# Will this change to a Trainium2 kernel pass its check?

The kernel runs 3 model parts in a row (vith, stable3, phimoe) on the 8 cores of one Trainium2 chip. It is written with Tile and Bass and kept as a source tree under src/, which a build step joins into one file. The check builds it, runs it in the instruction-level simulator with the race detector on, and compares the outputs with a reference. The source before the change passes.

## The change

~~~diff
--- a/src/common/sections.py
+++ b/src/common/sections.py
@@ -4,10 +4,7 @@
         "qkT P w_o w_up w_down own b_o b_down xo got mix mT h2 h2T x1 all2 hid0 hid1 part0 part1 part2 inbox y0 n1 nT row3 "
         "bcol rows4 angles raw3 w3 tmp3 alln hn w_o3 gates gates_f chosen chosen_b count route pick pick_g back gates_all "
         "chosen_all w_gate0 w_gate1 w_gate1b w_upm cs sn P3a0 P3a1 P3b0 P3b1 part3 y1 qkT3 qk3 v3 mix3 inbox3 mT3 rot turn "
-        "w_dn_b w_dn_a h hall y1b hid_rows sg hid4 hxT yx backs0 backs1 res inbox4 "
-    ).split(),
-    "phimoe_down": (
-        "backs0 backs1 inbox4 res y2 eye w_upm "
+        "w_dn_b w_dn_a h hall y1b hid_rows sg hid4 hxT yx backs0 backs1 res inbox4 y2 "
     ).split(),
 }
 def finished(k, name, a, d):
--- a/src/phimoe/finish.py
+++ b/src/phimoe/finish.py
@@ -14,6 +14,7 @@
     if i == 0:
         pe.wait_ge(s.r_b, 2 * GAIN)
         pe.wait_ge(s.r_m, GAIN)
+        dve.wait_ge(s.r_res, GAIN)
     pe.wait_ge(s.d_free, max(d - 1, 0))
     for r in range(8):
         op = pe.matmul(out, (T.backs0, T.backs1)[i][:, r, :], T.inbox4[:, r, :], start=r == 0, stop=r == 7)
--- a/src/phimoe/further.py
+++ b/src/phimoe/further.py
@@ -1,4 +1,3 @@
-import concourse.bass as bass
 from concourse.kernels.custom_comms import collective
 from src.common.softmax import multiply
 from src.common.types import ALL, BF, FN, OP
@@ -28,20 +27,24 @@
             multiply(k, experts.back_pieces(k, slot, i, c))
             sums = T.part4[:, i, c * 1024 : c * 1024 + 1024].rearrange("p (u n) -> p u n", u=2)
             k.dve.tensor_tensor(sums, slot[:], sums, OP.add)
-def add(k):
+def add(k, y2, out):
     nc, T = k.nc, k.t
     part, total = (nc.dram_tensor(n, [256, 2048], BF) for n in ("further_part", "further_total"))
     nc.sync.dma_start(out=part.rearrange("(i p) n -> p i n", i=2), in_=T.part4[:])
     collective(k.tc, "AllReduce", OP.add, ALL, ins=[part[:, :]], outs=[total[:, :]])
-    nc.sync.dma_start(out=T.extra[:], in_=total.rearrange("(i p) n -> p i n", i=2)[:, :, bass.ds(k.pid * 256, 256)])
-    k.dve.tensor_tensor(T.res[:], T.res[:], T.extra[:], OP.add)
-def passes(k, count, n=1):
+    for i in range(2):
+        rows = slice(128 * i, 128 * i + 128)
+        nc.sync.dma_start(out=T.part4[:, i], in_=total[rows, :])
+        nc.sync.dma_start(out=T.extra[:], in_=y2[i][:, :])
+        k.dve.tensor_tensor(T.extra[:], T.extra[:], T.part4[:, i], OP.add)
+        nc.sync.dma_start(out=out[rows, :], in_=T.extra[:], cond=k.pid == 0)
+def passes(k, count, y2, out, n=1):
     with k.tc.If(count > n * SLOTS, preferred_fallthrough_block=False):
         if n == 1:
             k.dve.memset(k.t.part4[:], 0.0)
         one(k)
         if n < PASSES - 1:
-            passes(k, count, n + 1)
+            passes(k, count, y2, out, n + 1)
         if n == 1:
-            add(k)
+            add(k, y2, out)
 
--- a/src/phimoe/order.py
+++ b/src/phimoe/order.py
@@ -4,21 +4,21 @@
 def first_pass(k, a, d, y1b):
     experts.clear(k)
     a, d = experts.gather(k, a, d)
-    a = held = experts.gates(k, a, d)
-    for h in range(2):
-        a = stable3_finish.fold_rows(k, 1, h, a)
-    stable3_finish.send_second(k, y1b, a)
-    d = experts.hidden(k, d, held)
+    a = experts.gates(k, a, d)
+    d = experts.hidden(k, d, a)
     warm.keep_d(k, d, some(k), 3)
     a = experts.units(k, a, d)
     warm.keep_d(k, d, some(k), 3)
     a, d = experts.down(k, a, d)
     finish.send_experts(k, a, d)
+    for h in range(2):
+        a = stable3_finish.fold_rows(k, 1, h, a)
+    stable3_finish.send_second(k, y1b, a)
     return a, d
 def some(k):
     return k.t.w_upm[:, 0].rearrange("p b n -> p (b n)")[:, :512]
 def output(k, a, d, y2):
-    warm.keep_d(k, d, some(k), 12)
+    warm.keep_d(k, d, some(k), 14)
     for i in range(2):
         d = finish.combine(k, i, d)
         finish.send_output(k, i, d, y2)
--- a/src/phimoe/plan.py
+++ b/src/phimoe/plan.py
@@ -33,8 +33,8 @@
     "y2": (199552, (128, 2, 256), BF, 8, 9),
     "part4": (143360, (128, 2, 2048), BF, 8, 9),
     "yx2": (151552, (128, 2048), BF, 8, 9),
-    "extra": (155648, (128, 2, 256), BF, 8, 9),
-    "back2": (156672, (128, 256), BF, 8, 9),
+    "extra": (155648, (128, 2048), BF, 8, 9),
+    "back2": (159744, (128, 256), BF, 8, 9),
 }
 EARLY = ["g_p", "b_p", "gates", "gates_all"]
 FIRST = [f"gate0{i}" for i in range(PIECES)] + [f"gate1{i}" for i in range(PIECES - 2)]
--- a/src/schedule.py
+++ b/src/schedule.py
@@ -1,4 +1,4 @@
-from src.common.exchange import GAIN, PAIR_GAIN, SENT
+from src.common.exchange import PAIR_GAIN, SENT
 from src.common.sections import finished
 from src.common.types import BF
 from src.phimoe import further
@@ -8,7 +8,7 @@
 def settle(k):
     s, pool = k.s, k.pool
     vith_sends = (s.t_mix, 1), (s.t_h2, 3), (s.t_n, 2), (s.t_p0, 2), (s.t_p1, 2), (s.t_p2, 2)
-    other_sends = (s.t_q0, 4), (s.t_q1, 4), (s.t_h, 1), (s.t_m, 1), (s.t_y, 7), (s.t_cr, 3), (s.hello, 1)
+    other_sends = (s.t_q0, 4), (s.t_q1, 4), (s.t_h, 1), (s.t_m, 1), (s.t_y, 9), (s.t_cr, 3), (s.hello, 1)
     for sem, n in vith_sends + other_sends:
         pool.wait_ge(sem, SENT * n)
 def store(k, out, src):
@@ -16,37 +16,34 @@
 def store_rows(k, out, rows):
     store(k, out.rearrange("(a b) n -> b a n", b=16), rows[:, :].rearrange("(a b) n -> b a n", b=16))
 def run(k):
-    tc, nc, s, outs, counted = k.tc, k.nc, k.s, k.outs, k.t.count
+    tc, nc, s, outs = k.tc, k.nc, k.s, k.outs
     y0 = nc.dram_tensor("y0_all", [768, 1280], BF, addr_space="Shared")
+    y1 = [nc.dram_tensor(f"y1_{g}", [256, 2560], BF, addr_space="Shared") for g in range(2)]
     y2 = [nc.dram_tensor(f"y2_{i}", [128, 2048], BF, addr_space="Shared") for i in range(2)]
-    y1, y1b = (nc.dram_tensor(n, [256, 2560], BF, addr_space="Shared") for n in ("y1_first", "y1_second"))
-    done = {(s.r_y00, PAIR_GAIN): [y0[:, :]], (s.r_y01, PAIR_GAIN): [y0[:, :]], (s.r_res, GAIN): [k.t.res[:]]}
-    done |= {(s.r_y10, PAIR_GAIN): [y1[:, :]], (s.r_y11, PAIR_GAIN): [y1b[:, :]]}
-    done |= {(s.t_m, SENT): [y1[:, :], y1b[:, :]]}
+    done = {(s.r_y00, PAIR_GAIN): [y0[:, :]], (s.r_y01, PAIR_GAIN): [y0[:, :]]}
+    done |= {(s.r_y10, PAIR_GAIN): [y1[0][:, :]], (s.r_y11, PAIR_GAIN): [y1[1][:, :]]}
+    done |= {(s.t_m, SENT): [y[:, :] for y in y1]}
+    done |= {(s.r_y20, PAIR_GAIN): [y2[0][:, :]], (s.r_y21, PAIR_GAIN): [y2[1][:, :]]}
     with tc.tile_critical(name="main", done=done):
         a, d = vith.front(k)
         a, d = vith.attention(k, a, d)
         a, d = vith.owner(k, a, d)
         a, d = vith.mlp_groups(k, a, d)
         a, d = stable3.first(k, a, d, y0)
-        a, d = stable3.second(k, a, d, y1)
+        a, d = stable3.second(k, a, d, y1[0])
         k.sp.wait_ge(s.t_q1, 4 * SENT)
-        a, d = phimoe.first_pass(k, a, d, y1b)
+        a, d = phimoe.first_pass(k, a, d, y1[1])
+        a, d = phimoe.output(k, a, d, y2)
         settle(k)
         done |= finished(k, "main", a, d)
     store_rows(k, outs[0], y0)
-    store_rows(k, outs[1][:256, :], y1)
-    (count,) = nc.values_load_multi_w_load_instructions(
-        counted[0:1, 0:1], min_val=0, max_val=256, skip_runtime_bounds_check_because="a count of 256 tokens", bass_reorder=False
-    )[1]
-    further.passes(k, count)
-    store_rows(k, outs[1][256:, :], y1b)
-    done = {(s.r_y20, PAIR_GAIN): [y2[0][:, :]], (s.r_y21, PAIR_GAIN): [y2[1][:, :]]}
-    with tc.tile_critical(name="phimoe_down", done=done):
-        a, d = phimoe.output(k, 0, 0, y2)
-        k.pool.wait_ge(s.t_y, 9 * SENT)
-        done |= finished(k, "phimoe_down", a, d)
+    for g in range(2):
+        store_rows(k, outs[1][256 * g : 256 * g + 256, :], y1[g])
     for i in range(2):
         store_rows(k, outs[2][128 * i : 128 * i + 128, :], y2[i])
+    (count,) = nc.values_load_multi_w_load_instructions(
+        k.t.count[0:1, 0:1], min_val=0, max_val=256, skip_runtime_bounds_check_because="a count of 256 tokens", bass_reorder=False
+    )[1]
+    further.passes(k, count, y2, outs[2])
     k.close.close()
 
~~~

## Review

The change merges the phimoe_down section into main, moves fold_rows and send_second after send_experts, and enlarges the tile extra. What does src/phimoe/plan.py place at which offsets, and what do the numbers 8 and 9 stand for?

~~~text
$ cat -n src/phimoe/plan.py | sed -n '1,80p'
1	from concourse import mybir
2	from src.common.types import BF, F32
3	from src.phimoe.config import PIECES
4	TENSORS = {
5	    "gates": (8352, (128, 2, 2), BF, 0, 8),
6	    "gates_all": (8896, (128, 2, 16), BF, 0, 8),
7	    "chosen_all": (8960, (128, 2, 16), BF, 4, 8),
8	    "gates_f": (11808, (128, 4), F32, 4, 8),
9	    "chosen": (11840, (128, 4), F32, 4, 8),
10	    "chosen_b": (11872, (128, 4), BF, 4, 8),
11	    "count": (11904, (128, 1), mybir.dt.int32, 4, 8),
12	    "route": (11936, (128, 72), F32, 4, 8),
13	    "pick": (12224, (128, 2, 128), BF, 4, 8),
14	    "pick_g": (12736, (128, 2, 128), BF, 4, 8),
15	    "back": (13248, (128, 256), BF, 4, 8),
16	    "w_gate0": (75776, (128, 16, 448), BF, 3, 8),
17	    "w_gate1": (90112, (128, 12, 448), BF, 3, 8),
18	    "w_gate1b": (100864, (128, 4, 448), BF, 4, 8),
19	    "w_upm": (104448, (128, 2, 16, 448), BF, 4, 8),
20	    "w_dn_b": (62720, (128, 3, 2048), BF, 7, 8),
21	    "w_dn_a": (31744, (128, 4, 2048), BF, 8, 8),
22	    "h": (58624, (64, 2048), BF, 7, 7),
23	    "hall": (190336, (128, 2, 2048), BF, 7, 8),
24	    "hid_rows": (4768, (128, 512), BF, 8, 8),
25	    "sg": (48128, (128, 448), F32, 8, 8),
26	    "hid4": (29696, (128, 4, 128), BF, 8, 8),
27	    "hxT": (25600, (128, 16, 128), BF, 8, 8),
28	    "yx": (165376, (128, 2048), BF, 9, 9),
29	    "backs0": (50944, (128, 8, 128), BF, 6, 9),
30	    "backs1": (162816, (128, 8, 128), BF, 6, 9),
31	    "inbox4": (200576, (128, 8, 256), BF, 8, 9),
32	    "res": (198528, (128, 2, 256), BF, 7, 9),
33	    "y2": (199552, (128, 2, 256), BF, 8, 9),
34	    "part4": (143360, (128, 2, 2048), BF, 8, 9),
35	    "yx2": (151552, (128, 2048), BF, 8, 9),
36	    "extra": (155648, (128, 2, 256), BF, 8, 9),
37	    "back2": (156672, (128, 256), BF, 8, 9),
38	}
39	EARLY = ["g_p", "b_p", "gates", "gates_all"]
40	FIRST = [f"gate0{i}" for i in range(PIECES)] + [f"gate1{i}" for i in range(PIECES - 2)]
41	MIDDLE = [f"gate1{i}" for i in range(PIECES - 2, PIECES)] + [f"up{x}{i}" for i in range(2) for x in range(2)]
42	MIDDLE_B = [f"up{x}{i}" for i in range(2, PIECES) for x in range(2)]
43	LATE_B = [f"dn1{j}" for j in range(3)]
44	LATE_A = [f"dn0{j}{h}" for j in range(3) for h in range(2)] + ["dn03", "dn13"]
~~~

The plan puts extra at 155648 with back2 moved from 156672 to 159744, and the two numbers look like first and last phases. Hazards to settle: bytes near 160256, the merged section's missing s.r_res hold, the t_y count, and the order of sends. Which files does src/ hold?

~~~text
$ wc -l src/*
    1 src/NAME
  206 src/build.py
   26 src/common/arena.py
   48 src/common/consts.py
   12 src/common/exchange.py
    7 src/common/flip.py
   19 src/common/fold.py
   12 src/common/kernel.py
   21 src/common/norm.py
   16 src/common/sections.py
   20 src/common/sems.py
   38 src/common/softmax.py
   11 src/common/stream.py
    5 src/common/types.py
   11 src/common/warm.py
   13 src/main.py
    5 src/phimoe/config.py
  113 src/phimoe/experts.py
   27 src/phimoe/finish.py
   46 src/phimoe/further.py
   54 src/phimoe/load.py
   14 src/phimoe/norm.py
   25 src/phimoe/order.py
   44 src/phimoe/plan.py
   62 src/phimoe/route.py
   51 src/schedule.py
   39 src/stable3/attend.py
    1 src/stable3/config.py
   27 src/stable3/finish.py
   21 src/stable3/load.py
  110 src/stable3/order.py
   45 src/stable3/out_proj.py
   32 src/stable3/plan.py
   77 src/stable3/qkv.py
   35 src/stable3/weights.py
   29 src/vith/attend.py
    3 src/vith/config.py
   24 src/vith/embed.py
   40 src/vith/finish.py
   43 src/vith/load.py
   55 src/vith/mlp.py
   45 src/vith/norm2.py
  155 src/vith/order.py
   47 src/vith/out_proj.py
   41 src/vith/plan.py
   36 src/vith/prep.py
   32 src/vith/qkv.py
 1844 total
~~~

The old schedule restarts output with a and d at 0 in the section phimoe_down, and holds s.r_res at the end of main. Which semaphores does src/phimoe/finish.py wait on and raise, and with what values?

~~~text
$ cat -n src/phimoe/finish.py | sed -n '1,27p'
1	from src.common.exchange import GAIN, push
2	from src.common.types import OP
3	from src.phimoe.config import ROWS
4	def send_input(k, after_a):
5	    k.pool.wait_ge(k.s.a_free, after_a)
6	    push(k, k.t.res[:], k.t.y1[ROWS, :2048], k.s.r_res, k.s.t_y, rearrange="R (i p) (S n) -> S (R p) i n", sizes={"i": 2, "S": 8})
7	def send_experts(k, after_a, after_d):
8	    k.pool.wait_ge(k.s.a_free, after_a)
9	    k.pool.wait_ge(k.s.d_free, after_d)
10	    push(k, k.t.inbox4[:], k.t.yx[:], k.s.r_m, k.s.t_m, rearrange="R p (S n) -> S p R n", sizes={"S": 8})
11	def combine(k, i, d):
12	    s, T, pe, dve = k.s, k.t, k.pe, k.dve
13	    out = k.pd[d % 2][:, 0, :256]
14	    if i == 0:
15	        pe.wait_ge(s.r_b, 2 * GAIN)
16	        pe.wait_ge(s.r_m, GAIN)
17	    pe.wait_ge(s.d_free, max(d - 1, 0))
18	    for r in range(8):
19	        op = pe.matmul(out, (T.backs0, T.backs1)[i][:, r, :], T.inbox4[:, r, :], start=r == 0, stop=r == 7)
20	    op.then_inc(s.d_full, 1)
21	    dve.wait_ge(s.d_full, d + 1)
22	    dve.tensor_tensor(T.y2[:, i], out, T.res[:, i], OP.add).then_inc(s.d_free, 1)
23	    return d + 1
24	def send_output(k, i, after_d, y2):
25	    k.pool.wait_ge(k.s.d_free, after_d)
26	    dst = y2[i][:, :].rearrange("p (r n) -> p r n", r=8)
27	    push(k, dst, k.t.y2[:, i], (k.s.r_y20, k.s.r_y21)[i], k.s.t_y, repeat="R p n -> S p R n")
~~~

The offsets in the plan need an allocator to become memory. How does src/common/arena.py place a tile with its two phase numbers, and does it check overlaps?

~~~text
$ cat -n src/common/arena.py | sed -n '1,26p'
1	from concourse import mybir
2	from src.common.consts import TENSORS as CONSTS
3	from src.phimoe.plan import TENSORS as PHIMOE
4	from src.stable3.plan import TENSORS as STABLE3
5	from src.vith.plan import TENSORS as VITH
6	BASE, END = 16640, 229344
7	TABLE = {**CONSTS, **VITH, **STABLE3, **PHIMOE}
8	def size(shape, dtype):
9	    n = mybir.dt.size(dtype)
10	    for d in shape[1:]:
11	        n *= d
12	    return n
13	def check_plan():
14	    rows = [(o, o + size(sh, dt), a, b, n) for n, (o, sh, dt, a, b) in TABLE.items()]
15	    for i, (lo, hi, a, b, n) in enumerate(rows):
16	        assert lo % 32 == 0 and BASE + hi <= END, (n, lo, hi)
17	        for lo2, hi2, a2, b2, m in rows[:i]:
18	            assert hi <= lo2 or hi2 <= lo or b < a2 or b2 < a, f"{n} {lo}-{hi} phases {a}-{b} and {m} {lo2}-{hi2} phases {a2}-{b2}"
19	def place(k):
20	    check_plan()
21	    nc = k.nc
22	    k.close.enter_context(nc.sbuf_tensor("arena", [128, END - BASE], mybir.dt.uint8))
23	    k.t = type("Tensors", (), {})()
24	    for name, (offset, shape, dtype, _, _) in TABLE.items():
25	        setattr(k.t, name, nc.alloc_sbuf_tensor_at(name, list(shape), dtype, offset=BASE + offset))
26	    k.pa, k.pd = ([nc.alloc_psum_tensor(f"{r}{i}", [128, 2, 512], mybir.dt.float32) for i in range(2)] for r in ("pa", "pd"))
~~~

The schedule calls output after first_pass in the new text. What does src/phimoe/order.py order, on which counters?

~~~text
$ cat -n src/phimoe/order.py | sed -n '1,25p'
1	from src.common import warm
2	from src.phimoe import experts, finish
3	from src.stable3 import finish as stable3_finish
4	def first_pass(k, a, d, y1b):
5	    experts.clear(k)
6	    a, d = experts.gather(k, a, d)
7	    a = held = experts.gates(k, a, d)
8	    for h in range(2):
9	        a = stable3_finish.fold_rows(k, 1, h, a)
10	    stable3_finish.send_second(k, y1b, a)
11	    d = experts.hidden(k, d, held)
12	    warm.keep_d(k, d, some(k), 3)
13	    a = experts.units(k, a, d)
14	    warm.keep_d(k, d, some(k), 3)
15	    a, d = experts.down(k, a, d)
16	    finish.send_experts(k, a, d)
17	    return a, d
18	def some(k):
19	    return k.t.w_upm[:, 0].rearrange("p b n -> p (b n)")[:, :512]
20	def output(k, a, d, y2):
21	    warm.keep_d(k, d, some(k), 12)
22	    for i in range(2):
23	        d = finish.combine(k, i, d)
24	        finish.send_output(k, i, d, y2)
25	    return a, d
~~~

The move of fold_rows and send_second concerns src/stable3/finish.py. Which tiles and semaphores do these functions use, and on which engines?

~~~text
$ cat -n src/stable3/finish.py | sed -n '1,27p'
1	from src.common.exchange import GAIN, credit, push
2	from src.common.fold import chunk, sums
3	def fold_rows(k, g, h, a):
4	    s, T, pe, act, rows, slot = k.s, k.t, k.pe, k.act, slice(32 + 32 * g, 64 + 32 * g), k.pa[a % 2]
5	    pe.wait_ge((s.r_in2, s.r_in3)[h], 2 * GAIN * (g + 1))
6	    pe.wait_ge(s.a_free, max(a - 1, 0))
7	    sums(k, slot, T.inbox3, 1280 * h, 320, last=False)
8	    for c in range(4):
9	        op = pe.matmul(slot[chunk(c), 0, :320], T.eye[:96, rows], T.y0[:, 320 * c : 320 * c + 320], start=False, stop=True)
10	    op.then_inc(s.a_full, 1)
11	    act.wait_ge(s.a_full, a + 1)
12	    for c in range(4):
13	        lo = 1280 * h + 320 * c
14	        op = act.copy((T.y1, T.y1b)[g][rows, lo : lo + 320], slot[chunk(c), 0, :320])
15	    op.then_inc(s.a_free, 1)
16	    return a + 1
17	def give_credit(k, after_a):
18	    k.pool.wait_ge(k.s.a_free, after_a)
19	    credit(k, k.s.cr2)
20	def send_first(k, y1, after_a):
21	    k.pool.wait_ge(k.s.a_free, after_a)
22	    dst = y1[:, :].rearrange("(i r p) n -> i r p n", i=2, r=8)
23	    push(k, dst, k.t.y1[32:64, :], k.s.r_y10, k.s.t_y, repeat="R (i p) n -> S i R p n", sizes={"i": 2})
24	def send_second(k, y1, after_a):
25	    k.pool.wait_ge(k.s.a_free, after_a)
26	    dst = y1[:, :].rearrange("(i r p) n -> i r p n", i=2, r=8)
27	    push(k, dst, k.t.y1b[64:96, :], k.s.r_y11, k.s.t_y, repeat="R (i p) n -> S i R p n", sizes={"i": 2})
~~~

The lines showed that fold_rows reads inbox3, eye and y0 and writes y1b rows 64 to 96. The tile yx holds 165376 to 169472 in phase 9 alone. What does src/stable3/plan.py place there for inbox3 and y1b?

~~~text
$ cat -n src/stable3/plan.py | sed -n '1,32p'
1	from src.common.types import BF, F32
2	TENSORS = {
3	    "row3": (9856, (128, 2, 480), BF, 2, 7),
4	    "bcol": (11776, (128, 20, 32), BF, 0, 2),
5	    "cs": (15616, (128, 4, 20), BF, 0, 7),
6	    "sn": (15776, (128, 4, 20), BF, 0, 7),
7	    "angles": (15936, (128, 2, 4, 10), BF, 0, 7),
8	    "raw3": (101376, (128, 3, 2, 10, 320), BF, 0, 3),
9	    "w3": (31744, (128, 10, 3, 320), BF, 2, 7),
10	    "tmp3": (195456, (128, 2, 960), F32, 2, 3),
11	    "alln": (190336, (128, 2, 8, 10, 32), BF, 4, 6),
12	    "hn": (200576, (128, 10, 512), BF, 4, 7),
13	    "w_o3": (16384, (128, 3, 2560), BF, 5, 7),
14	    "P3a0": (53504, (128, 2, 384), BF, 5, 7),
15	    "P3a1": (55040, (128, 2, 384), BF, 5, 7),
16	    "P3b0": (56576, (128, 2, 512), BF, 5, 7),
17	    "P3b1": (186496, (128, 2, 512), BF, 6, 7),
18	    "qkT3": (133120, (128, 8, 512), BF, 5, 7),
19	    "qk3": (141312, (128, 4, 8, 128), BF, 5, 7),
20	    "v3": (149504, (128, 4, 4, 81), BF, 5, 7),
21	    "part3": (152576, (128, 2, 2560), BF, 6, 7),
22	    "y1": (178816, (96, 2560), BF, 7, 9),
23	    "y1b": (20480, (96, 2560), BF, 8, 8),
24	    "mix3": (4768, (128, 4, 384), BF, 4, 7),
25	    "inbox3": (165376, (128, 2, 2560), BF, 5, 8),
26	    "mT3": (175616, (128, 2, 3, 128), BF, 5, 7),
27	    "rot": (210816, (128, 2, 8, 20), F32, 5, 7),
28	    "turn": (2848, (128, 2, 8, 20), F32, 5, 7),
29	}
30	SMALL = ["g_s", "b_s", "cos", "sin"]
31	EARLY = ["q0", "q1", "k0", "k1", "v0", "v1"]
32	LATE = ["w_o30", "w_o31", "w_o32"]
~~~

What does src/phimoe/experts.py do from line 77 on, in hidden, units and down, and which counters order yx?

~~~text
$ cat -n src/phimoe/experts.py | sed -n '77,113p'
77	def gates(k, a, d):
78	    s, T, pe, act, slot = k.s, k.t, k.pe, k.act, k.pa[a % 2]
79	    landed(k, "up17")
80	    for q, (free, n) in enumerate(((s.a_free, a - 1), (s.d_free, d - 1), (s.a_free, a), (s.d_free, d))):
81	        pe.wait_ge(free, n)
82	        op = multiply(k, unit_pieces(k, slot, "gate", range(4 * q, 4 * q + 4)))
83	    op.then_inc(s.a_full, 1)
84	    act.wait_ge(s.a_full, a + 1)
85	    act.activation(T.sg[:], slot[:, 0, :UNITS], FN.Silu).then_inc(s.a_free, 1)
86	    return a + 1
87	def hidden(k, d, after_a):
88	    s, T, pe, dve = k.s, k.t, k.pe, k.dve
89	    pe.wait_ge(s.d_free, max(d - 1, 0))
90	    multiply(k, unit_pieces(k, k.pd[d % 2], "up")).then_inc(s.d_full, 1)
91	    dve.wait_ge(s.a_free, after_a)
92	    dve.wait_ge(s.d_full, d + 1)
93	    dve.tensor_tensor(T.hid_rows[:, :UNITS], T.sg[:], k.pd[d % 2][:, 0, :UNITS], OP.mult).then_inc(s.d_free, 1)
94	    return d + 1
95	def units(k, a, after_d):
96	    s = k.s
97	    k.pe.wait_ge(s.d_free, after_d)
98	    k.pe.wait_ge(s.a_free, max(a - 1, 0))
99	    flip_units(k, k.pa[a % 2]).then_inc(s.a_full, 1)
100	    k.act.wait_ge(s.a_full, a + 1)
101	    flipped_units(k, k.act.copy, k.pa[a % 2]).then_inc(s.a_free, 1)
102	    return a + 1
103	def down(k, a, d):
104	    landed(k, "dn13")
105	    k.pe.wait_ge(k.s.a_free, a)
106	    for c in range(4):
107	        eng, free, full, n, slot = ring(k, c, a, d)
108	        k.pe.wait_ge(free, max(n - 1, 0))
109	        multiply(k, down_pieces(k, slot, c)).then_inc(full, 1)
110	        eng.wait_ge(full, n + 1)
111	        (eng.copy if c % 2 == 0 else eng.tensor_copy)(k.t.yx[:, c * 512 : c * 512 + 512], slot[:, 0, :]).then_inc(free, 1)
112	        a, d = a + (c % 2 == 0), d + c % 2
113	    return a, d
~~~

The plan has inbox3 at 165376 with 2*2560*2 = 10240 bytes, to 175616, and yx at 165376 with 4096 bytes; down writes yx before fold_rows reads inbox3 in the new order. Which lines wait on r_in2 or r_in3, or send into inbox3?

~~~text
$ grep -rnE 'r_in|inbox3|give_credit|cr2|t_y|r_res|s\.r_b|r_m\b|t_m\b' src
src/stable3/order.py:99:            finish.give_credit(k, a)
src/stable3/plan.py:25:    "inbox3": (165376, (128, 2, 2560), BF, 5, 8),
src/stable3/finish.py:5:    pe.wait_ge((s.r_in2, s.r_in3)[h], 2 * GAIN * (g + 1))
src/stable3/finish.py:7:    sums(k, slot, T.inbox3, 1280 * h, 320, last=False)
src/stable3/finish.py:17:def give_credit(k, after_a):
src/stable3/finish.py:19:    credit(k, k.s.cr2)
src/stable3/finish.py:23:    push(k, dst, k.t.y1[32:64, :], k.s.r_y10, k.s.t_y, repeat="R (i p) n -> S i R p n", sizes={"i": 2})
src/stable3/finish.py:27:    push(k, dst, k.t.y1b[64:96, :], k.s.r_y11, k.s.t_y, repeat="R (i p) n -> S i R p n", sizes={"i": 2})
src/stable3/out_proj.py:42:        k.pool.wait_ge(s.cr2, GAIN)
src/stable3/out_proj.py:45:    scatter_tile(k, T.inbox3[:, i % 2, cols], T.part3[:, i % 2, cols], (s.r_in2, s.r_in3)[h], (s.t_q0, s.t_q1)[i % 2])
src/schedule.py:11:    other_sends = (s.t_q0, 4), (s.t_q1, 4), (s.t_h, 1), (s.t_m, 1), (s.t_y, 7), (s.t_cr, 3), (s.hello, 1)
src/schedule.py:23:    done = {(s.r_y00, PAIR_GAIN): [y0[:, :]], (s.r_y01, PAIR_GAIN): [y0[:, :]], (s.r_res, GAIN): [k.t.res[:]]}
src/schedule.py:25:    done |= {(s.t_m, SENT): [y1[:, :], y1b[:, :]]}
src/schedule.py:47:        k.pool.wait_ge(s.t_y, 9 * SENT)
src/common/sections.py:6:        "chosen_all w_gate0 w_gate1 w_gate1b w_upm cs sn P3a0 P3a1 P3b0 P3b1 part3 y1 qkT3 qk3 v3 mix3 inbox3 mT3 rot turn "
src/common/sems.py:14:    "r_in0", "r_in1", "r_in2", "r_in3", "r_m",
src/common/sems.py:15:    "r_n1", "r_n2", "r_h", "r_b", "r_res",
src/common/sems.py:17:    "t_mix", "t_h2", "t_n", "t_h", "t_y", "t_cr",
src/common/sems.py:18:    "t_p0", "t_p1", "t_p2", "t_q0", "t_q1", "t_m",
src/common/sems.py:19:    "cr0", "cr2", "hello",
src/vith/mlp.py:55:    scatter_tile(k, k.t.inbox[:, 1 - g % 2, i], room, (s.r_in0, s.r_in1)[g % 2], sent)
src/vith/order.py:120:    finish.give_credit(k, g, d)
src/vith/finish.py:13:    return fold(k, d, T.inbox[:, 1 - g % 2], 0, 320, (s.r_in0, s.r_in1)[g % 2], 2 * GAIN * (g // 2 + 1), add, out)
src/vith/finish.py:14:def give_credit(k, g, after_d):
src/vith/finish.py:21:    push(k, dst, src, (k.s.r_y00, k.s.r_y01)[u > 0], k.s.t_y, repeat="R (i p) n -> S i R p n", sizes={"i": 2 * groups})
src/phimoe/route.py:55:        push(k, backs[:], T.back[:, i * 128 : i * 128 + 128], k.s.r_b, k.s.t_y, repeat="R p n -> S p R n")
src/phimoe/finish.py:6:    push(k, k.t.res[:], k.t.y1[ROWS, :2048], k.s.r_res, k.s.t_y, rearrange="R (i p) (S n) -> S (R p) i n", sizes={"i": 2, "S": 8})
src/phimoe/finish.py:10:    push(k, k.t.inbox4[:], k.t.yx[:], k.s.r_m, k.s.t_m, rearrange="R p (S n) -> S p R n", sizes={"S": 8})
src/phimoe/finish.py:15:        pe.wait_ge(s.r_b, 2 * GAIN)
src/phimoe/finish.py:16:        pe.wait_ge(s.r_m, GAIN)
src/phimoe/finish.py:27:    push(k, dst, k.t.y2[:, i], (k.s.r_y20, k.s.r_y21)[i], k.s.t_y, repeat="R p n -> S p R n")
src/phimoe/load.py:27:    k.sp.wait_ge(k.s.r_in0, 2 * GAIN)
~~~

fold_rows goes through sums in src/common/fold.py. Which rows and columns of inbox3 does sums read?

~~~text
$ cat -n src/common/fold.py | sed -n '1,19p'
1	from src.common.types import OP
2	def chunk(c):
3	    return slice(32 * c, 32 * c + 32)
4	def sums(k, slot, inbox, lo, width, last=True):
5	    for i in range(2):
6	        for c in range(4):
7	            cols = slice(lo + c * width, lo + c * width + width)
8	            op = k.pe.matmul(slot[chunk(c), 0, :width], k.t.sel[:, i, :], inbox[:, i, cols], start=i == 0, stop=i == 1 and last)
9	    return op
10	def fold(k, d, inbox, lo, width, recv, arrivals, add, out):
11	    s, pe, dve, slot = k.s, k.pe, k.dve, k.pd[d % 2]
12	    pe.wait_ge(recv, arrivals)
13	    pe.wait_ge(s.d_free, max(d - 1, 0))
14	    sums(k, slot, inbox, lo, width).then_inc(s.d_full, 1)
15	    dve.wait_ge(s.d_full, d + 1)
16	    for c in range(4):
17	        op = dve.tensor_tensor(out(c), slot[chunk(c), 0, :width], add(c), OP.add)
18	    op.then_inc(s.d_free, 1)
19	    return d + 1
~~~

The out-projection send waits on cr2 at src/stable3/out_proj.py line 42. For which chunk does pool wait there, and which blocks of inbox3 does each send fill?

~~~text
$ cat -n src/stable3/out_proj.py | sed -n '20,45p'
20	        pe.wait_ge(s.a_free, after_a)
21	        pe.wait_ge(s.cst, 5)
22	        for w in ("w_o30", "w_o31", "w_o32"):
23	            pe.wait_ge(s.ld[N[w] % 16], 16 * (N[w] // 16 + 1))
24	    pe.wait_ge(free, max(n - 1, 0))
25	    for u in range(2):
26	        lo = c * 640 + u * 320
27	        for j in range(3):
28	            op = pe.matmul(ps[:, u, :320], T.mT3[:, i % 2, j, :], T.w_o3[:, j, lo : lo + 320], start=j == 0, stop=j == 2)
29	    op.then_inc(full, 1)
30	    eng.wait_ge(full, n + 1)
31	    if i >= 2:
32	        eng.wait_ge(sent, 2 * SENT)
33	    out = T.part3[:, i % 2, c * 640 : c * 640 + 640].rearrange("p (u n) -> p u n", u=2)
34	    (eng.copy if eng is k.act else eng.tensor_copy)(out, ps[:, :, :320]).then_inc(free, 1)
35	    return n + 1
36	def send(k, i, h, after_a, after_d):
37	    s, T = k.s, k.t
38	    cols = slice(h * 1280, h * 1280 + 1280)
39	    if i == 1 and h == 1:
40	        k.pool.wait_ge(s.hn, 4)
41	    if i == 2 and h == 0:
42	        k.pool.wait_ge(s.cr2, GAIN)
43	    k.pool.wait_ge(s.a_free, after_a)
44	    k.pool.wait_ge(s.d_free, after_d)
45	    scatter_tile(k, T.inbox3[:, i % 2, cols], T.part3[:, i % 2, cols], (s.r_in2, s.r_in3)[h], (s.t_q0, s.t_q1)[i % 2])
~~~

The plans of stable3 and phimoe are read; tiles of src/vith/plan.py alive in phases 8 and 9 may share bytes 155648 to 160256 with extra and back2. Which tiles live there, and where is y0?

~~~text
$ cat -n src/vith/plan.py | sed -n '1,41p'
1	from src.common.types import BF, F32
2	TENSORS = {
3	    "b_qkv": (2848, (1, 3, 160), BF, 0, 0),
4	    "row_qkv": (3808, (1, 3, 160), BF, 0, 0),
5	    "hT": (16384, (128, 10, 768), BF, 0, 0),
6	    "xn": (31744, (128, 2, 1280), BF, 0, 0),
7	    "w_raw": (44544, (128, 3, 10, 160), BF, 0, 0),
8	    "w_qkv": (54144, (128, 3, 10, 160), BF, 0, 0),
9	    "xs": (190336, (128, 6, 1280), BF, 0, 0),
10	    "qk": (36864, (128, 6, 4, 128), BF, 0, 1),
11	    "v": (63744, (128, 6, 2, 81), BF, 0, 1),
12	    "qkT": (65696, (128, 4, 768), BF, 0, 1),
13	    "P": (16384, (128, 2, 6, 768), BF, 1, 1),
14	    "w_o": (75776, (128, 10, 1280), BF, 0, 2),
15	    "w_up": (139776, (128, 10, 640), BF, 0, 4),
16	    "w_down": (152576, (128, 5, 1280), BF, 0, 5),
17	    "own": (165376, (96, 1280), BF, 0, 2),
18	    "b_o": (205696, (96, 1280), BF, 0, 2),
19	    "b_down": (208256, (96, 1280), BF, 0, 3),
20	    "xo": (190336, (96, 1280), F32, 1, 2),
21	    "got": (167936, (96, 8, 160), BF, 1, 2),
22	    "mix": (170496, (128, 6, 160), BF, 1, 2),
23	    "mT": (172416, (128, 10, 96), BF, 2, 2),
24	    "h2": (174336, (96, 1280), BF, 2, 2),
25	    "h2T": (176896, (128, 3, 10, 2, 16), BF, 2, 4),
26	    "x1": (178816, (96, 1280), F32, 2, 6),
27	    "all2": (16384, (128, 3, 8, 10, 2, 16), BF, 2, 4),
28	    "hid0": (50944, (128, 5, 256), BF, 3, 5),
29	    "hid1": (53504, (128, 5, 256), BF, 3, 4),
30	    "part0": (56064, (128, 1280), BF, 3, 4),
31	    "part1": (58624, (128, 1280), BF, 3, 6),
32	    "part2": (61184, (128, 1280), BF, 3, 6),
33	    "inbox": (64256, (128, 2, 2, 1280), BF, 3, 6),
34	    "y0": (183936, (96, 1280), BF, 3, 8),
35	    "n1": (186496, (96, 1280), BF, 3, 5),
36	    "nT": (189056, (128, 2, 10, 32), BF, 3, 6),
37	}
38	FIRST = ["x0", "x1", "g_a", "b_a", "w_k", "w_v", "b_k", "b_v", "x2", "x3", "x4", "x5", "b_q", "w_q"]
39	SECOND = [f"own{t}" for t in range(6)] + ["g_m", "b_m", "b_up", "b_o", "b_down"]
40	W_O = ["w_o0", "w_o1"]
41	THIRD = ["w_up", "w_down"]
~~~

The deciding question is whether yx copies in down are ordered with the landings and folds of inbox3, whose reads now come after them. Which result does the check print?

## Verdict

1. The change moves both fold_rows and send_second in first_pass behind down and send_experts, merges the output section into main, and enlarges extra.
2. Shared bytes: inbox3 is 165376 to 175616 (2*2560*2 = 10240 bytes, phases 5 to 8); yx starts at 165376, with 2048*2 = 4096 bytes, phase 9. check_plan compares declared phases, so it cannot see the new order.
3. Before: fold_rows made PE wait for r_in2 and r_in3 at 4*GAIN and read inbox3 ahead of hidden, units and down. down waits for a_free at a, so it followed the folds' ACT copies.
4. Now ACT and DVE copy into yx (experts.py line 111) with no such wait ahead of them in first_pass; remote arrivals from out_proj.py line 45 for i = 2 and 3 are awaited later. The first fold reads inbox3 columns 0 to 1280 after a_free at a-1, while ACT's copy c=2 writes columns 1024 to 1536. Nothing there orders either pair. The data would also be wrong.
5. Closed: t_y rises from 7 to 9 with two output pushes; combine gains r_res on DVE. extra ends at 159744, back2 at 160256, below backs1 at 162816; w_up and w_down end in phases 4 and 5. w_dn_a, hxT and y1b are disjoint.
6. Open: Tile's ordering of add's DRAM stores, and the wording of reports. The yx race weighs most, likely reported first as a data race.

Forecast: data race.

## The check

~~~text
tile_stack_vith_stable3_phimoe.py: 45 modules, 1682 lines
E   concourse.bass_interp.WorkerRaceCondition: Worker process crashed during simulation: 1 (exit code 1), 2 (exit code 1), 3 (exit code 1), 4 (exit code 1), 5 (exit code 1), 6 (exit code 1), 7 (exit code 1), 8 (exit code 1)
E   Worker 1 raised bass_rust.RaceCondition: Multi-core race on timed_kernel/yx_192: prior op issued by core 0, current op issued by core 0 (detected on core 0)
E   WRITE(timed_kernel/yx_192) without proper synchronization with prior op WRITE(timed_kernel/inbox3_165) that updates r_in2 to 54, but this WRITE only waited on r_in2 >= 32.
E   Prior Instruction I-2811 :  PL RemoteDMABroadcastHostgenTriggerAnt wait:S[d_free]>=57 out=[dt.bfloat16@timed_kernel/inbox3_165_set:[[5120, 128], [1, 1280]]] in=[dt.bfloat16@timed_kernel/part3_161_set:[[5120, 128], [1, 1280]]] contiguous_bytes=2560 remote_sem=128 remote_sem_name=r_in2 local_sem_update=SyncUpdate(sync_type='semaphore', id=151, ant_name='t_q0', update_mode='sem-add-imm', update_value=16, update_reg=None) src_stride_d=4194304 src_stride_i=262144 src_stride_j=0 dst_stride_s=4194304 dst_stride_i=262144 dst_stride_j=0 dim_i=16 dim_j=1 dst_shared=False cce=0 cce_dtype=0 replica_group_size=8 port_peer_only=False  layer=timed_kernel
E   Current Instruction I-3117 : ACT TensorCopy wait:S[a_full]>=105 out=[dt.bfloat16@timed_kernel/yx_192_set:[[2048, 128], [1, 512]]] in=[dt.float32@pa0_set:[[1024, 128], [1, 512]]]  update:S[a_free]++1 layer=timed_kernel
E   Prior WRITE AP: PhysicalAccessPattern(ap=[[5120, 16], [1, 1280]], offset=0, dtype=dt.bfloat16, dynamic_ap_info=None, memref='timed_kernel/inbox3_165', memsetref='timed_kernel/inbox3_165_set', shape_register=None, bass_ap=None)
E   Current WRITE AP: PhysicalAccessPattern(ap=[[2048, 128], [1, 512]], offset=0, dtype=dt.bfloat16, dynamic_ap_info=None, memref='timed_kernel/yx_192', memsetref='timed_kernel/yx_192_set', shape_register=None, bass_ap=None)
E   Shadow view of prior WRITE:102
E   Shadow view of current WRITE:1966
E   Prior Instruction Traceback:
E     File "test_sim_stack_vith_stable3_phimoe.py", line 1161, in test_tile_stack_vith_stable3_phimoe
E       _rtest()
E     File "test_sim_stack_vith_stable3_phimoe.py", line 867, in test_tile_stack_vith_stable3_phimoe
E       _ret = tile_stack_vith_stable3_phimoe_kernel(tc, ins, outs)
E     File "src/main.py:13, in tile_stack_vith_stable3_phimoe_kernel
E       schedule__run(common_kernel__open_kernel(tc, ins, outs))
E     File "src/schedule.py:33, in schedule__run
E       a, d = stable3_order__second(k, a, d, y1[0])
E     File "src/stable3/order.py:108, in stable3_order__second
E       a, d = stable3_order__pair(k, 2, a, d, qk=fold, scores=fold, weights=norm, values=send)
E     File "src/stable3/order.py:60, in stable3_order__pair
E       a, d = stable3_order__chunk(k, t, 1, a, d, flipped)
E     File "src/stable3/order.py:16, in stable3_order__chunk
E       stable3_out_proj__send(k, i, c // 2, a, d)
E     File "src/stable3/out_proj.py:45, in stable3_out_proj__send
E       common_exchange__scatter_tile(k, T.inbox3[:, i % 2, cols], T.part3[:, i % 2, cols], (s.r_in2, s.r_in3)[h], (s.t_q0, s.t_q1)[i % 2])
E     File "src/common/exchange.py:10, in common_exchange__scatter_tile
E       common_exchange__push(k, inbox, part, recv, sent, rearrange="R (S p) n -> S (R p) n")
E     File "src/common/exchange.py:8, in common_exchange__push
E       k.pool.remote_dma_broadcast_einops(dst, src, recv, sent, **pattern)
E     File "concourse/bass.py", line 830, in remote_dma_broadcast_einops
E   Current Instruction Traceback:
E     File "test_sim_stack_vith_stable3_phimoe.py", line 1161, in test_tile_stack_vith_stable3_phimoe
E       _rtest()
E     File "test_sim_stack_vith_stable3_phimoe.py", line 867, in test_tile_stack_vith_stable3_phimoe
E       _ret = tile_stack_vith_stable3_phimoe_kernel(tc, ins, outs)
E     File "src/main.py:13, in tile_stack_vith_stable3_phimoe_kernel
E       schedule__run(common_kernel__open_kernel(tc, ins, outs))
E     File "src/schedule.py:35, in schedule__run
...
E     File "src/phimoe/experts.py:111, in phimoe_experts__down
E       (eng.copy if c % 2 == 0 else eng.tensor_copy)(k.t.yx[:, c * 512 : c * 512 + 512], slot[:, 0, :]).then_inc(free, 1)
E   caused by RuntimeError: in instruction I-3117: OpDebugInfo(OpDebugInfoData { op_name: None, tensorizer_id: None, filename: Some("tile_stack_vith_stable3_phimoe.py"), lineno: Some(442), bass_funcname: Some("phimoe_experts__down"), kernel_name: Some("test_tile_stack_vith_stable3_phimoe:timed_kernel"), 
E   (The other workers' errors are in this exception's `raised`, and on stderr.)
1 failed
~~~

## Finding the cause

The check printed a RaceCondition: ACT's yx copy against the inbox3 landing counted on r_in2. A cure could move yx off inbox3; in the three plans read, bytes 204672 on look free in phases 8 and 9. What does src/common/consts.py place there?

~~~text
$ cat -n src/common/consts.py | sed -n '1,48p'
1	from src.common.types import AX, BF, EPS, F32, NEG, OP
2	COLS = {"g_a": (0, 10), "b_a": (10, 10), "g_m": (20, 10), "b_m": (30, 10), "b_up": (40, 5), "g_s": (45, 20), "b_s": (65, 20), "g_p": (85, 16), "b_p": (101, 16)}
3	TENSORS = {
4	    "eye": (0, (128, 128), BF, 0, 8),
5	    "low": (256, (128, 128), BF, 0, 8),
6	    "lowT": (512, (128, 128), BF, 0, 8),
7	    "one_row": (768, (1, 128), BF, 0, 8),
8	    "rows4": (13760, (128, 128), BF, 0, 8),
9	    "sel": (1024, (128, 2, 32), BF, 0, 8),
10	    "cols": (1152, (128, 117), BF, 0, 8),
11	    "colf": (1408, (128, 117), F32, 0, 8),
12	    "eps": (1888, (128, 2), F32, 0, 8),
13	    "st": (1920, (128, 3, 4, 6), F32, 0, 8),
14	    "mv": (2208, (128, 3, 8), F32, 0, 8),
15	    "rcp": (2304, (128, 2, 8), F32, 0, 8),
16	    "upper": (7840, (128, 128), BF, 0, 8),
17	    "one_all": (8096, (128, 128), BF, 0, 8),
18	    "zero": (8384, (128, 128), F32, 0, 0),
19	}
20	def make(k):
21	    t, s, dve, pool = k.t, k.s, k.dve, k.pool
22	    pool.memset(t.zero[:], 0.0).then_inc(s.cst, 1)
23	    pool.wait_ge(s.cst, 1)
24	    pool.affine_select(t.eye[:], t.zero[:], pattern=[[-1, 128]], compare_op=OP.not_equal, fill=1.0, base=0, channel_multiplier=1).then_inc(s.cst, 1)
25	    pool.affine_select(t.low[:], t.zero[:], pattern=[[-1, 128]], compare_op=OP.is_ge, fill=NEG, base=0, channel_multiplier=1)
26	    pool.affine_select(t.lowT[:], t.zero[:], pattern=[[1, 128]], compare_op=OP.is_ge, fill=NEG, base=0, channel_multiplier=-1)
27	    pool.memset(t.qk[:], 1.0).then_inc(s.cst, 1)
28	    pool.affine_select(t.upper[:], t.zero[:], pattern=[[-1, 128]], compare_op=OP.is_ge, fill=1.0, base=0, channel_multiplier=1)
29	    pool.memset(t.one_all[:], 1.0).then_inc(s.cst, 1)
30	    dve.memset(t.eps[:, 0:1], EPS)
31	    dve.memset(t.eps[:, 1:2], -0.5)
32	    dve.memset(t.one_row[:], 1.0)
33	    dve.memset(t.sel[:], 0.0)
34	    dve.memset(t.rows4[:], 0.0)
35	    dve.memset(t.bcol[:], 0.0)
36	    dve.memset(t.v[:, :, :, 80:81], 1.0).then_inc(s.cst_d, 1)
37	def make_sel(k):
38	    t, s, dve = k.t, k.s, k.dve
39	    dve.wait_ge(s.cst, 2)
40	    dve.wait_ge(s.cst_d, 1)
41	    for c in range(4):
42	        dve.memset(t.rows4[32 * c : 32 * c + 1, :], 1.0)
43	    with k.nc.allow_low_precision("sums of 0 and 1"):
44	        for i in range(2):
45	            op = dve.tensor_reduce(t.sel[:, i, i * 16 : i * 16 + 16], t.eye[:].rearrange("p (r q) -> p q r", q=16), AX.X, OP.add)
46	    op.then_inc(s.cst_d, 1)
47	def col(k, name, j, rows=slice(0, 128)):
48	    return k.t.colf[rows, COLS[name][0] + j : COLS[name][0] + j + 1]
~~~

The tile inbox4 at 200576 lies on hn, and the folds' r_in waits formerly preceded send_experts on each core. What does src/phimoe/norm.py make pool wait for before it sends h, which raises r_h?

~~~text
$ cat -n src/phimoe/norm.py | sed -n '1,14p'
1	from src.common import norm
2	from src.common.exchange import SENT, push
3	from src.phimoe.config import ROWS
4	def root(k, n, after_a):
5	    for c in range(4):
6	        k.dve.wait_ge(k.s.a_free, after_a[c // 2])
7	        last = norm.part(k, n, k.t.y1[ROWS, :2048], ROWS, 2048, [c])
8	    norm.root(k, n, ROWS, last)
9	def send(k, n):
10	    for sem in (k.s.t_p1, k.s.t_p2):
11	        k.dve.wait_ge(sem, 2 * SENT)
12	    norm.center(k, n, k.t.y1[ROWS, :2048], ROWS, k.t.h[ROWS, :])
13	    k.pool.wait_ge(k.s.n_xn, n + 1)
14	    push(k, k.t.hall[:], k.t.h[ROWS, :], k.s.r_h, k.s.t_h, repeat="R (i p) n -> S (R p) i n", sizes={"i": 2})
~~~

The question for hn is which reads of it come last. What does qkv.project in src/stable3/qkv.py read, and how do rotate and columns follow?

~~~text
$ cat -n src/stable3/qkv.py | sed -n '1,77p'
1	from concourse import mybir
2	from src.common.exchange import GAIN
3	from src.common.flip import blocks
4	from src.common.stream import N
5	from src.common.types import OP
6	from src.stable3.config import HEADS, KT
7	I32, ONE = mybir.dt.int32, 0x3F80
8	def order_tokens(k, g):
9	    s, T = k.s, k.t
10	    k.pool.wait_ge((s.r_n1, s.r_n2)[g], GAIN)
11	    for t in range(2 * g, 2 * g + 2):
12	        src = T.alln[:, g, :, :, t % 2 * 16 : t % 2 * 16 + 16].rearrange("p r j q -> p j r q")
13	        k.pool.tensor_copy(T.hn[:, :, t * 128 : t * 128 + 128].rearrange("p j (r q) -> p j r q", r=8), src).then_inc(s.hn, 1)
14	def prepare(k, after_a):
15	    T, pool = k.t, k.pool
16	    pool.memset(T.mix3[:, :, 320:], 0.0)
17	    for n in ("cos", "sin"):
18	        pool.wait_ge(k.s.ld[N[n] % 16], 16 * (N[n] // 16 + 1))
19	    for h in range(2):
20	        half = slice(h * 10, h * 10 + 10)
21	        pool.tensor_copy(T.cs[:, :, half], T.angles[:, 0])
22	        pool.tensor_scalar(T.sn[:, :, half], T.angles[:, 1], 2.0 * h - 1.0, None, OP.mult)
23	    pool.wait_ge(k.s.a_full, after_a)
24	    pool.memset(T.v3[:, :, :, 80:81], 1.0)
25	    pool.memset(T.qk3[:, :, :HEADS, 80:82].bitcast(I32), 0)
26	    pool.memset(T.qk3[:, :, HEADS:, 80:82].bitcast(I32), ONE)
27	    pool.memset(T.qk3[:, :, :, 82:].bitcast(I32), 0).then_inc(k.s.cst_d, 1)
28	def project(k, part, t, n, js=range(KT)):
29	    s, T, pe, act = k.s, k.t, k.pe, k.act
30	    slot, parts = k.pa[n % 2], {"qk": (0, 1), "v": (2,)}[part]
31	    if js[0] == 0:
32	        pe.wait_ge(s.hn, t + 1)
33	        pe.wait_ge(s.cb_d, 10)
34	        pe.wait_ge(s.a_free, max(n - 1, 0))
35	    for j in js:
36	        tokens = T.hn[:, j, t * 128 : t * 128 + 128]
37	        for u, x in enumerate(parts):
38	            pe.matmul(slot[:, u, :320], tokens, T.w3[:, j, x], start=j == 0, stop=False)
39	    if js[-1] < KT - 1:
40	        return n
41	    for u, x in enumerate(parts):
42	        op = pe.matmul(slot[:, u, :320], T.rows4[:], T.row3[:, :, x * 160 : x * 160 + 160], start=False, stop=True)
43	    op.then_inc(s.a_full, 1)
44	    act.wait_ge(s.cst_d, 3)
45	    act.wait_ge(s.a_full, n + 1)
46	    heads = slot[:, : len(parts), :320].rearrange("p s (h e) -> p s h e", e=80)
47	    if part == "v":
48	        act.copy(T.v3[:, t, :, :80], heads[:, 0]).then_inc(s.a_free, 1)
49	    else:
50	        act.wait_ge(s.rp, 2 * max(t - 1, 0))
51	        rot, rest = (x.rearrange("p (s h) e -> p s h e", s=2) for x in (T.rot[:, t % 2], T.qk3[:, t]))
52	        act.copy(rot, heads[:, :, :, :20])
53	        act.copy(rest[:, :, :, 20:80], heads[:, :, :, 20:]).then_inc(s.a_free, 1)
54	    return n + 1
55	def rotate(k, t, after_a):
56	    s, T, dve = k.s, k.t, k.dve
57	    cs, sn = (x[:, t, :].unsqueeze(1).to_broadcast([128, 8, 20]) for x in (T.cs, T.sn))
58	    rot, turn = T.rot[:, t % 2], T.turn
59	    dve.wait_ge(s.cst_d, 3)
60	    dve.wait_ge(s.a_free, after_a)
61	    dve.wait_ge(s.rp, 2 * t)
62	    dve.tensor_tensor(turn[:, 0], rot, cs, OP.mult)
63	    dve.tensor_tensor(turn[:, 1, :, :10], rot[:, :, 10:], sn[:, :, :10], OP.mult)
64	    dve.tensor_tensor(turn[:, 1, :, 10:], rot[:, :, :10], sn[:, :, 10:], OP.mult).then_inc(s.rp, 1)
65	    dve.wait_ge(s.rp, 2 * t + 1)
66	    dve.tensor_tensor(T.qk3[:, t, :, :20], turn[:, 0], turn[:, 1], OP.add).then_inc(s.rp, 1)
67	def columns(k, t, a):
68	    s, T = k.s, k.t
69	    out = blocks(k.pa[a % 2], 8, 128)
70	    k.pe.wait_ge(s.rp, 2 * t + 2)
71	    k.pe.wait_ge(s.a_free, max(a - 1, 0))
72	    for i in range(8):
73	        op = k.pe.transpose(out[:, i, :], T.qk3[:, t, i, :], T.eye[:])
74	    op.then_inc(s.a_full, 1)
75	    k.act.wait_ge(s.a_full, a + 1)
76	    k.act.copy(T.qkT3[:, :, t * 128 : t * 128 + 128], out).then_inc(s.a_free, 1)
77	    return a + 1
~~~

The waits ahead of the routing's sends of backs are unseen. On which counters does src/phimoe/route.py order its pushes?

~~~text
$ cat -n src/phimoe/route.py | sed -n '1,62p'
1	from src.common.exchange import push
2	from src.common.stream import N
3	from src.common.types import AX, BF, OP
4	from src.phimoe.config import SLOTS
5	def choose(k, after_d):
6	    s, T, dve = k.s, k.t, k.dve
7	    for n in (N["gates"], N["gates_all"]):
8	        dve.wait_ge(s.ld[n % 16], 16 * (n // 16 + 1))
9	    dve.wait_ge(s.d_free, after_d)
10	    dve.tensor_scalar(T.chosen_all[:], T.gates_all[:], 0.0, None, OP.not_equal)
11	    dve.tensor_copy(T.gates_f[:], T.gates[:].rearrange("p i x -> p (i x)")).then_inc(s.gate, 1)
12	    dve.wait_ge(s.gate, 1)
13	    dve.tensor_scalar(T.chosen[:], T.gates_f[:], 0.0, None, OP.not_equal)
14	    dve.tensor_scalar(T.chosen_b[:], T.gates_f[:], 0.0, None, OP.not_equal).then_inc(s.gate, 1)
15	def places(k, d):
16	    s, T, pe, dve = k.s, k.t, k.pe, k.dve
17	    ps = k.pd[d % 2][:, 0]
18	    pe.wait_ge(s.gate, 2)
19	    pe.wait_ge(s.d_free, max(d - 1, 0))
20	    first, second = T.chosen_b[:, :2], T.chosen_b[:, 2:]
21	    pe.matmul(ps[:, 0:2], T.upper[:], first, start=True, stop=True)
22	    pe.matmul(ps[:, 2:4], T.upper[:], second, start=True, stop=False)
23	    pe.matmul(ps[:, 2:4], T.one_all[:], first, start=False, stop=True)
24	    for i in range(2):
25	        pe.matmul(ps[:, 72:88], T.one_all[:], T.chosen_all[:, i], start=i == 0, stop=i == 1)
26	    pe.matmul(ps[:, 8:72], T.one_all[:], T.upper[:, :64], start=True, stop=True).then_inc(s.d_full, 1)
27	    dve.wait_ge(s.d_full, d + 1)
28	    dve.tensor_copy(T.route[:, :4], ps[:, :4])
29	    dve.tensor_reduce(T.count[:], ps[:, 72:88], AX.X, OP.max).then_inc(s.gate, 1)
30	    dve.tensor_copy(T.route[:, 8:], ps[:, 8:72]).then_inc(s.d_free, 1)
31	    dve.wait_ge(s.d_free, d + 1)
32	    seat(k).then_inc(s.gate, 1)
33	    return d + 1
34	def seat(k):
35	    T, dve = k.t, k.dve
36	    row = T.route[:, 8:]
37	    for i in range(2):
38	        for x in range(2):
39	            c = slice(2 * i + x, 2 * i + x + 1)
40	            cols = slice(x * SLOTS, x * SLOTS + SLOTS)
41	            dve.tensor_scalar(T.pick[:, i, cols], row, T.route[:, c], T.chosen[:, c], OP.is_equal, OP.mult)
42	            op = dve.tensor_scalar(T.pick_g[:, i, cols], row, T.route[:, c], T.gates_f[:, c], OP.is_equal, OP.mult)
43	    return op
44	def first_pass(k, d):
45	    s, T, pe, dve = k.s, k.t, k.pe, k.dve
46	    pe.wait_ge(s.gate, 4)
47	    pe.wait_ge(s.d_free, max(d - 1, 0))
48	    flip_back(k, k.pd[d % 2]).then_inc(s.d_full, 1)
49	    dve.wait_ge(s.d_full, d + 1)
50	    dve.tensor_copy(T.back[:], flipped(k.pd[d % 2])).then_inc(s.d_free, 1)
51	    return d + 1
52	def send(k):
53	    T = k.t
54	    for i, backs in enumerate((T.backs0, T.backs1)):
55	        push(k, backs[:], T.back[:, i * 128 : i * 128 + 128], k.s.r_b, k.s.t_y, repeat="R p n -> S p R n")
56	def flipped(slot):
57	    return slot[:, 0, :128].bitcast(BF)
58	def flip_back(k, slot):
59	    out = flipped(slot).rearrange("p (i t) -> p i t", i=2)
60	    for i in range(2):
61	        op = k.pe.transpose(out[:, i, :], k.t.pick_g[:, i, :], k.t.eye[:])
62	    return op
~~~

The tile yx may have readers or writers beyond down and send_experts. Which lines of the whole source name yx or hn?

~~~text
$ grep -rnE '\byx\b|T\.hn|t\.hn|"hn"' src
src/stable3/plan.py:12:    "hn": (200576, (128, 10, 512), BF, 4, 7),
src/stable3/qkv.py:13:        k.pool.tensor_copy(T.hn[:, :, t * 128 : t * 128 + 128].rearrange("p j (r q) -> p j r q", r=8), src).then_inc(s.hn, 1)
src/stable3/qkv.py:36:        tokens = T.hn[:, j, t * 128 : t * 128 + 128]
src/common/sections.py:7:        "w_dn_b w_dn_a h hall y1b hid_rows sg hid4 hxT yx backs0 backs1 res inbox4 y2 "
src/common/sems.py:10:    "hn",
src/phimoe/experts.py:111:        (eng.copy if c % 2 == 0 else eng.tensor_copy)(k.t.yx[:, c * 512 : c * 512 + 512], slot[:, 0, :]).then_inc(free, 1)
src/phimoe/plan.py:28:    "yx": (165376, (128, 2048), BF, 9, 9),
src/phimoe/finish.py:10:    push(k, k.t.inbox4[:], k.t.yx[:], k.s.r_m, k.s.t_m, rearrange="R p (S n) -> S p R n", sizes={"S": 8})
~~~

The constants end below 16384, and the pool push raising r_h waits for n_xn. The grep gave yx one writer line and one reader line. Does a yx clear of inbox3 let the check run on?

The message names ACT's copy into yx (experts.py line 111) against the remote landing in inbox3 issued at out_proj.py line 45: r_in2 is updated to 54, while the copy had only waited for 32. Both tiles start at offset 165376 (src/phimoe/plan.py line 28, src/stable3/plan.py line 25). Before the change, fold_rows with g = 1 waited for 2*16*2 = 64 on r_in2 and r_in3 and read inbox3 before down. The change moved the two folds behind send_experts in src/phimoe/order.py, so inbox3 is still live when yx is written. The patch places yx at 204672, directly after inbox4 (200576 + 4096). It ends at 208768, inside the dead hn and below rot at 210816, and its phases become 8 to 9.

~~~diff
--- a/src/phimoe/plan.py
+++ b/src/phimoe/plan.py
@@ -25,7 +25,7 @@
     "sg": (48128, (128, 448), F32, 8, 8),
     "hid4": (29696, (128, 4, 128), BF, 8, 8),
     "hxT": (25600, (128, 16, 128), BF, 8, 8),
-    "yx": (165376, (128, 2048), BF, 9, 9),
+    "yx": (204672, (128, 2048), BF, 8, 9),
     "backs0": (50944, (128, 8, 128), BF, 6, 9),
     "backs1": (162816, (128, 8, 128), BF, 6, 9),
     "inbox4": (200576, (128, 8, 256), BF, 8, 9),
~~~

The check likely passes: yx no longer shares bytes with inbox3, and hn's last projections on PE precede down's matmuls, which ACT and DVE await before copying. The late folds and the early send_experts stay as the change has them.

~~~text
tile_stack_vith_stable3_phimoe.py: 45 modules, 1682 lines
Relative error of output 0 in the simulator: 3.509e-03
Relative error of output 1 in the simulator: 5.019e-03
Relative error of output 2 in the simulator: 6.047e-03
1 passed
~~~

## Why

In src/phimoe/order.py the change moves the two fold_rows calls for g = 1, with their waits for 64 on r_in2 and r_in3, behind experts.down. The plans start both inbox3 and yx at offset 165376, so the copies in down (src/phimoe/experts.py line 111) write bytes where arrivals are not yet awaited and the folds have yet to read. The check raised a RaceCondition: ACT's write to yx had waited only for 32 on r_in2, while the inbox3 arrival raised it to 54. Moving yx to 204672, with the late folds kept, passed. That run removes the overlap for arrivals and fold reads together, so it does not isolate the fold reads. With inbox3 and yx sharing bytes, both folds ahead of down passed and both behind it raced; with separate bytes, both behind it passed.

Read before the verdict: src/phimoe/plan.py:1-80, src/phimoe/finish.py:1-27, src/common/arena.py:1-26, src/phimoe/order.py:1-25, src/stable3/finish.py:1-27, src/stable3/plan.py:1-32, src/phimoe/experts.py:77-113, src/common/fold.py:1-19, src/stable3/out_proj.py:20-45, src/vith/plan.py:1-41.
